# Will this change to a Trainium2 kernel pass its check?

The kernel runs 3 model parts in a row (electra, cnx2, lstm) on the 8 cores of one Trainium2 chip. It is written with Tile and Bass and kept as a source tree under src/, which a build step joins into one file. The check builds it, runs it in the instruction-level simulator with the race detector on, and compares the outputs with a reference. The source before the change passes.

## The change

~~~diff
--- a/src/lstm/chunks.py
+++ b/src/lstm/chunks.py
@@ -12,7 +12,7 @@
         return self.rows == BATCH
     def tile(self, kit, name):
         return kit.tile(f"{name}{self.q}")
-CHUNKS = [Chunk(q, first, steps) for q, (first, steps) in enumerate(((0, 4), (4, 4), (8, 2), (10, 1), (11, 1)))]
-LANDING = (0, 1, 0, 2, 1)
+CHUNKS = [Chunk(q, first, steps) for q, (first, steps) in enumerate(((0, 4), (4, 4), (8, 3), (11, 1)))]
+LANDING = (0, 1, 2, 0)
 PIECES = sorted({c.piece for c in CHUNKS})
 
--- a/src/lstm/leave.py
+++ b/src/lstm/leave.py
@@ -7,9 +7,11 @@
 def total(kit, psum, ex, c):
     nc, parts, y2 = kit.nc, c.parts(kit), c.tile(kit, "y2_")
     ps = psum.tile([P, 512], F32, name="y2_ps", tag="one")
+    out = ps[0 : c.rows, 0:CELLS]
+    nc.tensor.matmul(out, lhsT=kit.tile(f"pick{c.piece}")[:], rhs=kit.norm8[:, 2, :], start=True, stop=False)
     for r in range(8):
-        nc.tensor.matmul(ps[0 : c.rows, 0:CELLS], lhsT=tables.columns_of(kit, c.piece, r), rhs=parts[:, r * CELLS : (r + 1) * CELLS], start=r == 0, stop=r == 7)
-    nc.vector.tensor_tensor(y2[:], ps[0 : c.rows, 0:CELLS], c.tile(kit, "base")[:], ALU.add)
+        nc.tensor.matmul(out, lhsT=tables.columns_of(kit, c.piece, r), rhs=parts[:, r * CELLS : (r + 1) * CELLS], start=False, stop=r == 7)
+    nc.vector.tensor_tensor(y2[:], out, c.tile(kit, "o_in")[:], ALU.add)
     ex.gather((landing(kit, c), y2[:], "R (g i) c -> S (R i) (g c)", dict(i=c.piece)))
 def store(kit, c):
     kit.store(kit.outs[2][c.start : c.start + c.rows, :], landing(kit, c))
--- a/src/lstm/mlp.py
+++ b/src/lstm/mlp.py
@@ -9,18 +9,16 @@
         for k in range(K):
             nc.tensor.matmul(out, lhsT=kit.w_mup[:, k, m * P : (m + 1) * P], rhs=h[:, :, k, :], start=k == 0, stop=k == K - 1)
         nc.scalar.activation(hid[:, m, :], ps[:, 0 : c.rows], ACT.Relu, bias=kit.l_col("b_mup", m), scale=1.0)
-def down(kit, psum, ex, c):
-    (narrow if c.narrow else wide)(kit, psum, ex, c)
-def wide(kit, psum, ex, c):
+def down(kit, psum, ex, c, n):
     nc, hid, part = kit.nc, c.tile(kit, "m_hid"), c.tile(kit, "part_out")
-    for n in range(DIM // WIDTH):
-        ps = psum.tile([P, 512], F32, name="mdown_ps", tag="one")
-        for k in range(KH):
-            nc.tensor.matmul(ps[0 : c.rows, :], lhsT=hid[:, k, :], rhs=kit.w_mdown[:, k, n * WIDTH : (n + 1) * WIDTH], start=k == 0, stop=k == KH - 1)
-        copy = nc.vector.tensor_copy if n % 2 else nc.scalar.copy
-        copy(part[0 : c.rows, n * WIDTH : (n + 1) * WIDTH], ps[0 : c.rows, :])
-    ex.scatter((c.parts(kit), part[0 : c.rows, :], "R (S i) c -> S (R i) c", dict(i=c.piece)))
-def narrow(kit, psum, ex, c):
+    ps = psum.tile([P, 512], F32, name="mdown_ps", tag="one")
+    for k in range(KH):
+        nc.tensor.matmul(ps[0 : c.rows, :], lhsT=hid[:, k, :], rhs=kit.w_mdown[:, k, n * WIDTH : (n + 1) * WIDTH], start=k == 0, stop=k == KH - 1)
+    copy = nc.vector.tensor_copy if n % 2 else nc.scalar.copy
+    copy(part[0 : c.rows, n * WIDTH : (n + 1) * WIDTH], ps[0 : c.rows, :])
+    if n == THIRDS - 1:
+        ex.scatter((c.parts(kit), part[0 : c.rows, :], "R (S i) c -> S (R i) c", dict(i=c.piece)))
+def down_at_once(kit, psum, ex, c):
     nc, hid, part = kit.nc, c.tile(kit, "m_hid"), c.tile(kit, "part_out")
     rows, half = slice(0, THIRDS * BATCH), WIDTH // 2
     for i in range(2):
--- a/src/lstm/norm.py
+++ b/src/lstm/norm.py
@@ -16,7 +16,6 @@
     mid, h = tile("n_mid", CELLS), c.tile(kit, "normed")[:]
     nc.vector.scalar_tensor_tensor(mid, v[:], both[:, 0:1], vectors[:, 0, :], ALU.subtract, ALU.mult)
     nc.vector.scalar_tensor_tensor(h, mid, var, vectors[:, 1, :], ALU.mult, ALU.add)
-    nc.vector.tensor_tensor(c.tile(kit, "base")[:], v[:], vectors[:, 2, :], ALU.add)
 def turned(kit, psum, ex, c):
     nc, n, h, out = kit.nc, c.rows, c.tile(kit, "normed"), c.tile(kit, "hT_out")
     ident = kit.ident[0:n, 0:n]
--- a/src/lstm/pipeline.py
+++ b/src/lstm/pipeline.py
@@ -5,12 +5,12 @@
 GAPS = {
     0: [("fill", 1, 0), ("load", 0)], 1: [("fill", 1, 1), ("load", 1)], 2: [("fill", 2, 0), ("load", 2)], 3: [("fill", 2, 1), ("load", 3)],
     4: [("project", 0), ("load", 4)], 5: [("fill", 3, 0), ("norm", 0), ("load", 5)], 6: [("turn", 0), ("fill", 3, 1), ("load", 6)],
-    7: [("up", 0), ("old", 1, 0)], 8: [("project", 1), ("old", 1, 1)], 9: [("down", 0), ("norm", 1), ("old", 0, 0)],
-    10: [("turn", 1), ("project", 2), ("total", 0), ("old", 0, 1)], 11: [("up", 1), ("project", 3), ("norm", 2)],
+    7: [("up", 0), ("old", 1, 0)], 8: [("project", 1), ("down", 0, 0), ("old", 1, 1)], 9: [("down", 0, 1), ("norm", 1), ("old", 0, 0)],
+    10: [("turn", 1), ("down", 0, 2), ("old", 0, 1)], 11: [("project", 2), ("up", 1)],
 }
 TAIL = [
-    ("turn", 2), ("down", 1), ("norm", 3), ("project", 4), ("store", 0), ("turn", 3), ("up", 2), ("total", 1), ("norm", 4), ("down", 2), ("up", 3),
-    ("down", 3), ("store", 1), ("turn", 4), ("total", 2), ("total", 3), ("store", 2), ("up", 4), ("down", 4), ("total", 4), ("store", 3), ("store", 4),
+    ("norm", 2), ("project", 3), ("down", 1, 0), ("turn", 2), ("down", 1, 1), ("norm", 3), ("down", 1, 2), ("total", 0), ("turn", 3), ("up", 2), ("store", 0),
+    ("down", 2, 0), ("down", 2, 1), ("down", 2, 2), ("up", 3), ("down", 3), ("total", 1), ("store", 1), ("total", 2), ("total", 3), ("store", 2), ("store", 3),
 ]
 class Pipeline:
     def __init__(self, kit, work, psum, ex, stream):
@@ -36,8 +36,8 @@
         norm.turned(self.kit, self.psum, self.ex, CHUNKS[q])
     def up(self, q):
         mlp.up(self.kit, self.psum, CHUNKS[q])
-    def down(self, q):
-        mlp.down(self.kit, self.psum, self.ex, CHUNKS[q])
+    def down(self, q, *third):
+        (mlp.down if third else mlp.down_at_once)(self.kit, self.psum, self.ex, CHUNKS[q], *third)
     def total(self, q):
         leave.total(self.kit, self.psum, self.ex, CHUNKS[q])
     def store(self, q):
--- a/src/lstm/plan.py
+++ b/src/lstm/plan.py
@@ -18,12 +18,12 @@
         Buffer("l_b_o", [1, CELLS], BF, "start", "tail"),
         Buffer("w_mup", [P, K, HID], BF, "enter", "tail"),
         Buffer("w_mdown", [P, KH, DIM], BF, "enter", "tail"),
-        Buffer("norm8", [8, 3, CELLS], BF, "start", "conv1"),
+        Buffer("norm8", [8, 3, CELLS], BF, "start", "tail"),
     ]
     for n in PIECES:
         out += [
-            Buffer(f"pick{n}", [8, 8 * n], BF, "conv1", "conv1"),
-            Buffer(f"vectors{n}", [8 * n, 3, CELLS], BF, "conv1", "tail"),
+            Buffer(f"pick{n}", [8, 8 * n], BF, "conv1", "tail"),
+            Buffer(f"vectors{n}", [8 * n, 2, CELLS], BF, "conv1", "tail"),
             Buffer(f"spread{n}", [8 * n, 15 * n], BF, "conv1", "tail"),
             Buffer(f"mean{n}", [8 * n, 8 * n], F32, "conv1", "tail"),
         ]
@@ -35,7 +35,6 @@
             Buffer(f"o_out{q}", [P, CELLS], F32, "steps", "tail"),
             Buffer(f"normed{q}", [c.rows, CELLS], BF, "steps", "tail"),
             Buffer(f"o_in{q}", [c.rows, CELLS], F32, "start", "tail"),
-            Buffer(f"base{q}", [c.rows, CELLS], F32, "steps", "tail"),
             Buffer(f"y2_{q}", [c.rows, CELLS], BF, "steps", "tail"),
             Buffer(f"hT_out{q}", [P, K, c.piece], BF, "steps", "tail"),
             Buffer(f"hT_in{q}", [P, 8, K, c.piece], BF, "start", "tail"),
--- a/src/lstm/project.py
+++ b/src/lstm/project.py
@@ -1,32 +1,20 @@
-from src.common.kit import ALU, F32, P
+from src.common.kit import F32, P
 from src.lstm.config import BATCH, CELLS, K, THIRDS, state_column
 def run(kit, psum, ex, c):
-    (narrow if c.narrow else wide)(kit, psum, ex, c)
-def state(kit, step, k):
-    col = state_column(k)
-    return kit.trail[:, step, col : col + BATCH]
-def wide(kit, psum, ex, c):
-    out = c.tile(kit, "o_out")[0 : c.rows, :]
+    nc, out, x = kit.nc, c.tile(kit, "o_out"), c.tile(kit, "x_cols")
     ps = psum.tile([P, 512], F32, name="proj_ps", tag="one")
-    rows = [ps[st * BATCH : (st + 1) * BATCH, 0:CELLS] for st in range(c.steps)]
-    for st in range(c.steps):
-        kit.nc.tensor.matmul(rows[st], lhsT=kit.ones_row[:, 0:BATCH], rhs=kit.l_b_o[:], start=True, stop=False)
+    width = CELLS // THIRDS if c.narrow else CELLS
+    tiles = [(c.first, slice(j * width, (j + 1) * width)) for j in range(THIRDS)] if c.narrow else [(c.first + st, slice(0, CELLS)) for st in range(c.steps)]
+    band = lambda i: slice(i * BATCH, (i + 1) * BATCH)
+    all_rows = slice(0, len(tiles) * BATCH)
+    for i, (step, cols) in enumerate(tiles):
+        nc.tensor.matmul(ps[band(i), 0:width], lhsT=kit.ones_row[:, 0:BATCH], rhs=kit.l_b_o[:, cols], start=True, stop=False)
+        nc.tensor.matmul(ps[band(i), 0:width], lhsT=kit.ident[all_rows, band(i)], rhs=x[all_rows, 0:width], start=False, stop=False)
     for k in range(K):
-        for st in range(c.steps):
-            kit.nc.tensor.matmul(rows[st], lhsT=state(kit, c.first + st, k), rhs=kit.l_w_o[:, k, :], start=False, stop=k == K - 1)
-    kit.nc.vector.tensor_tensor(out, ps[0 : c.rows, 0:CELLS], c.tile(kit, "x_cols")[0 : c.rows, :], ALU.add)
-    ex.scatter((c.tile(kit, "o_in")[:], out, "R (S i) c -> S (R i) c", dict(i=c.piece)))
-def narrow(kit, psum, ex, c):
-    n = CELLS // THIRDS
-    part, cols = slice(0, THIRDS * BATCH), [slice(j * n, (j + 1) * n) for j in range(THIRDS)]
-    out, x = c.tile(kit, "o_out")[part, 0:n], c.tile(kit, "x_cols")[part, 0:n]
-    ps = psum.tile([P, 512], F32, name="proj_ps", tag="one")
-    rows = [ps[j * BATCH : (j + 1) * BATCH, 0:n] for j in range(THIRDS)]
-    for j in range(THIRDS):
-        kit.nc.tensor.matmul(rows[j], lhsT=kit.ones_row[:, 0:BATCH], rhs=kit.l_b_o[:, cols[j]], start=True, stop=False)
-    for k in range(K):
-        for j in range(THIRDS):
-            kit.nc.tensor.matmul(rows[j], lhsT=state(kit, c.first, k), rhs=kit.l_w_o[:, k, cols[j]], start=False, stop=k == K - 1)
-    kit.nc.vector.tensor_tensor(out, ps[part, 0:n], x, ALU.add)
-    ex.scatter((c.tile(kit, "o_in")[:], out, "R (n S i) c -> S (R i) (n c)", dict(n=THIRDS, i=c.piece)))
+        for i, (step, cols) in enumerate(tiles):
+            at = state_column(k)
+            nc.tensor.matmul(ps[band(i), 0:width], lhsT=kit.trail[:, step, at : at + BATCH], rhs=kit.l_w_o[:, k, cols], start=False, stop=k == K - 1)
+    nc.scalar.copy(out[all_rows, 0:width], ps[all_rows, 0:width])
+    form, sizes = ("R (n S i) c -> S (R i) (n c)", dict(n=THIRDS, i=c.piece)) if c.narrow else ("R (S i) c -> S (R i) c", dict(i=c.piece))
+    ex.scatter((c.tile(kit, "o_in")[:], out[all_rows, 0:width], form, sizes))
 
--- a/src/lstm/tables.py
+++ b/src/lstm/tables.py
@@ -16,12 +16,10 @@
     nc.tensor.transpose(ps[0:8, 0:m], core[0:m, :], ident)
     nc.vector.tensor_copy(kit.tile(f"pick{n}")[:], ps[0:8, 0:m])
 def vectors(kit, psum, n):
-    m, wide = 8 * n, 2 * CELLS
-    for lo in (0, wide):
-        cols = min(3 * CELLS, lo + wide) - lo
-        ps = psum.tile([P, 512], F32, name="norm8_ps", tag="one")
-        kit.nc.tensor.matmul(ps[0:m, 0:cols], lhsT=kit.tile(f"pick{n}")[:], rhs=kit.norm8[:].rearrange("r v c -> r (v c)")[:, lo : lo + cols], start=True, stop=True)
-        kit.nc.scalar.copy(kit.tile(f"vectors{n}")[:].rearrange("p v c -> p (v c)")[:, lo : lo + cols], ps[0:m, 0:cols])
+    m, cols = 8 * n, 2 * CELLS
+    ps = psum.tile([P, 512], F32, name="norm8_ps", tag="one")
+    kit.nc.tensor.matmul(ps[0:m, 0:cols], lhsT=kit.tile(f"pick{n}")[:], rhs=kit.norm8[:, 0:2, :].rearrange("r v c -> r (v c)"), start=True, stop=True)
+    kit.nc.scalar.copy(kit.tile(f"vectors{n}")[:].rearrange("p v c -> p (v c)"), ps[0:m, 0:cols])
 def columns_of(kit, n, r):
     return kit.tile(f"spread{n}")[:, 7 * n - n * r : 15 * n - n * r]
 
--- a/src/schedule.py
+++ b/src/schedule.py
@@ -59,6 +59,7 @@
     ffn.up(kit, psum)
     taps.build(kit, 0, range(3, 6))
     ffn.down(kit, work, psum)
+    stream.run(cnx2_load.rest(kit))
     electra_out.send(kit, ex)
 def second_layer(kit, ex, work, psum, stream):
     nc = kit.nc
@@ -82,7 +83,7 @@
         warm.spin(kit, psum, 6)
         up.run(kit, work, psum, b)
         stream.hold(kit.tile(f"hid{b}")[0:1, 0, 0:16])
-        stream.run(lstm_load.drive(kit, 3) + lstm_load.projection(kit) if b else lstm_load.drive(kit, 0, 1))
+        stream.run(lstm_load.drive(kit, 2, 3) if b else lstm_load.drive(kit, 0, 1))
         down.partial(kit, work, psum, ex, b)
         if b == 0:
             taps.build(kit, 1, range(3, 5))
@@ -100,7 +101,7 @@
                 cnx2_out.turned(kit, ex, half)
         if b == 0:
             stream.hold(kit.u1[0:1, 5, 0:16])
-            stream.run(cnx2_load.rest(kit) + lstm_load.drive(kit, 2))
+            stream.run(lstm_load.projection(kit))
     cnx2_out.rows(kit, psum, ex)
 def third_layer(kit, ex, work, psum, stream):
     psum.use(gates_a=[0, 1], gates_b=[2, 3], one=[4, 5, 6])
~~~

## Review

Nothing has been printed yet beyond the change itself, which moves loads in src/schedule.py, lengthens buffer lives in src/lstm/plan.py and reorders src/lstm/pipeline.py. Which loads, holds and stages does src/schedule.py issue, and in which order around the moved stream.run lines?

~~~text
$ cat -n src/schedule.py | sed -n '1,80p'
1	from concourse import bass, mybir
2	from src.common import consts, warm, zone
3	from src.common.arena import Arena
4	from src.common.exchange import Exchange
5	from src.common.kit import BF, Kit
6	from src.common.psum import Banks
7	from src.common.stream import Stream
8	from src.electra import attention, ffn, load as electra_load, mix, out as electra_out, plan as electra_plan, qkv
9	from src.cnx2 import down, enter, load as cnx2_load, out as cnx2_out, plan as cnx2_plan, taps, up
10	from src.cnx2.config import BLOCKS, HALO, HALVES, KD, MAIN, WINDOW
11	from src.cnx2.conv import Conv, send
12	from src.lstm import load as lstm_load, plan as lstm_plan, start, tables
13	from src.electra.config import HEAD, OWN
14	from src.lstm import gates
15	from src.lstm.chunks import CHUNKS, LANDING, PIECES
16	from src.lstm.config import DIM, KIN, TRAIL
17	from src.lstm.pipeline import Pipeline
18	ENGINES = {getattr(mybir.EngineType, x) for x in ("PE", "Activation", "DVE", "Pool", "SP")}
19	def run(tc, ins, outs):
20	    kit = Kit(tc, ins, outs)
21	    ex = Exchange(kit, 48)
22	    with tc.tile_pool(name="arena", bufs=1) as pool, tc.tile_pool(name="work", bufs=2) as work, tc.tile_pool(name="banks", bufs=1, space=bass.MemoryType.PSUM) as banks:
23	        kit.sb = Arena(pool, consts.buffers() + electra_plan.buffers() + cnx2_plan.buffers() + lstm_plan.buffers())
24	        psum = Banks(banks)
25	        zone.lay_out(kit, heads=HEAD, own=OWN, blocks=KD * MAIN, width=KD * WINDOW, trail=TRAIL)
26	        ex.landing("zone", "size_in0", "size_in1", "y1T_in")
27	        ex.landing(*[f"part_in{i}" for i in set(LANDING)], *[f"{name}{c.q}" for c in CHUNKS for name in ("o_in", "hT_in")])
28	        ex.landing_in_dram("y0_d", [640, 512], BF)
29	        ex.landing_in_dram("y1_d", [384, 768], BF)
30	        for c in CHUNKS[:-1]:
31	            ex.landing_in_dram(f"y2_d{c.q}", [c.rows, DIM], BF)
32	        with ex.open(), tc.manual_schedule(engines=ENGINES):
33	            stream = Stream(kit)
34	            first_layer(kit, ex, work, psum, stream)
35	            second_layer(kit, ex, work, psum, stream)
36	            third_layer(kit, ex, work, psum, stream)
37	def first_layer(kit, ex, work, psum, stream):
38	    stream.run(electra_load.first(kit))
39	    consts.build(kit)
40	    psum.use(one=[0, 1, 2, 3, 4, 5, 6])
41	    warm.spin(kit, psum, 8)
42	    columns = [electra_load.vectors(kit), cnx2_load.vectors(kit), lstm_load.vectors(kit)]
43	    stream.run(columns[0].loads("act"))
44	    everyones, own = lstm_load.small(kit)
45	    stream.run(columns[1].loads("pool") + columns[2].loads("pool"))
46	    stream.run(electra_load.own_rows(kit) + electra_load.rest(kit) + cnx2_load.gains(kit) + everyones + lstm_load.back(kit, 0, 1))
47	    qkv.run(kit, psum)
48	    psum.use(two=[0, 2], mix=[4], low=[6], high=[7])
49	    attention.run(kit, work, psum)
50	    psum.use(one=[0, 1, 2, 3, 4, 5, 6])
51	    mix.send(kit, ex)
52	    stream.hold(kit.mix_in[0:1, 0, 0:16])
53	    stream.run(electra_load.last(kit) + cnx2_load.first(kit) + own + lstm_load.back(kit, 2, 3))
54	    for c in columns[1:]:
55	        c.turn(psum)
56	    taps.build(kit, 0, range(3))
57	    warm.spin(kit, psum, 6)
58	    mix.run(kit, work, psum)
59	    ffn.up(kit, psum)
60	    taps.build(kit, 0, range(3, 6))
61	    ffn.down(kit, work, psum)
62	    electra_out.send(kit, ex)
63	def second_layer(kit, ex, work, psum, stream):
64	    nc = kit.nc
65	    psum.use(one=[0, 1, 2], sum=[3, 6], two=[4], small=[6])
66	    enter.run(kit, psum)
67	    conv = Conv(kit, psum, 0)
68	    for half in HALVES:
69	        conv.run(half)
70	    for b in range(BLOCKS):
71	        send(kit, work, psum, ex, b, conv)
72	        if b == 0:
73	            enter.residual(kit, 0, kit.taken0, 0, WINDOW, masked=True)
74	            taps.build(kit, 1, range(2))
75	            taps.build(kit, 1, range(2, 3), nc.scalar)
76	        else:
77	            down.keep_full(kit, 0, totals)
78	            enter.residual(kit, 1, [kit.x1_full[:, a, :] for a in range(KD)], HALO, MAIN)
79	            for n in PIECES:
80	                tables.build(kit, work, psum, n)
~~~

The printed part of src/schedule.py shows the buffer plans joined into one Arena at line 23. Which start and end stages does src/lstm/plan.py give the LSTM buffers, landings and per-chunk tiles?

~~~text
$ cat -n src/lstm/plan.py | sed -n '1,70p'
1	from src.common.arena import Buffer
2	from src.common.kit import BF, F32, P
3	from src.lstm.chunks import CHUNKS, LANDING, PIECES
4	from src.lstm.config import BATCH, CELLS, DIM, GATES, HID, K, KH, STEPS, TRAIL, WIDE
5	def buffers():
6	    out = [
7	        Buffer("l_rows", [P, P], BF, "start", "mix"),
8	        Buffer("l_cols", [P, P], F32, "start", "tail"),
9	        Buffer("w_back", [P, K, GATES], BF, "start", "steps"),
10	        Buffer("w_in", [P, K, GATES], BF, "start", "steps"),
11	        Buffer("b_in", [1, GATES], BF, "start", "steps"),
12	        Buffer("h0", [BATCH, DIM], BF, "start", "drive"),
13	        Buffer("c0", [BATCH, CELLS], BF, "start", "drive"),
14	        Buffer("h0T", [P, K, BATCH], BF, "start", "steps"),
15	        Buffer("cell", [P, WIDE], F32, "start", "steps"),
16	        Buffer("zone", [P, STEPS * TRAIL], BF, "start", "tail"),
17	        Buffer("l_w_o", [P, K, CELLS], BF, "enter", "tail"),
18	        Buffer("l_b_o", [1, CELLS], BF, "start", "tail"),
19	        Buffer("w_mup", [P, K, HID], BF, "enter", "tail"),
20	        Buffer("w_mdown", [P, KH, DIM], BF, "enter", "tail"),
21	        Buffer("norm8", [8, 3, CELLS], BF, "start", "conv1"),
22	    ]
23	    for n in PIECES:
24	        out += [
25	            Buffer(f"pick{n}", [8, 8 * n], BF, "conv1", "conv1"),
26	            Buffer(f"vectors{n}", [8 * n, 3, CELLS], BF, "conv1", "tail"),
27	            Buffer(f"spread{n}", [8 * n, 15 * n], BF, "conv1", "tail"),
28	            Buffer(f"mean{n}", [8 * n, 8 * n], F32, "conv1", "tail"),
29	        ]
30	    out += [Buffer(f"part_in{i}", [P, DIM], BF, "start", "tail") for i in set(LANDING)]
31	    for c in CHUNKS:
32	        q = c.q
33	        out += [
34	            Buffer(f"x_cols{q}", [P, CELLS], BF, "drive", "tail"),
35	            Buffer(f"o_out{q}", [P, CELLS], F32, "steps", "tail"),
36	            Buffer(f"normed{q}", [c.rows, CELLS], BF, "steps", "tail"),
37	            Buffer(f"o_in{q}", [c.rows, CELLS], F32, "start", "tail"),
38	            Buffer(f"base{q}", [c.rows, CELLS], F32, "steps", "tail"),
39	            Buffer(f"y2_{q}", [c.rows, CELLS], BF, "steps", "tail"),
40	            Buffer(f"hT_out{q}", [P, K, c.piece], BF, "steps", "tail"),
41	            Buffer(f"hT_in{q}", [P, 8, K, c.piece], BF, "start", "tail"),
42	            Buffer(f"m_hid{q}", [P, KH, c.rows], BF, "steps", "tail"),
43	            Buffer(f"part_out{q}", [P, DIM], BF, "steps", "tail"),
44	        ]
45	    return out
~~~

The plan lines show buffers keyed by stage names and chunk quantities. What do rows, piece, narrow and parts mean for a three-step chunk, and how do the chunks share part_in landings?

~~~text
$ cat -n src/lstm/chunks.py | sed -n '1,30p'
1	from src.lstm.config import BATCH
2	class Chunk:
3	    def __init__(self, q, first, steps):
4	        self.q, self.first, self.steps = q, first, steps
5	        self.rows = steps * BATCH
6	        self.piece = self.rows // 8
7	        self.start = first * BATCH
8	    def parts(self, kit):
9	        return kit.tile(f"part_in{LANDING[self.q]}")[0 : self.rows, :]
10	    @property
11	    def narrow(self):
12	        return self.rows == BATCH
13	    def tile(self, kit, name):
14	        return kit.tile(f"{name}{self.q}")
15	CHUNKS = [Chunk(q, first, steps) for q, (first, steps) in enumerate(((0, 4), (4, 4), (8, 2), (10, 1), (11, 1)))]
16	LANDING = (0, 1, 0, 2, 1)
17	PIECES = sorted({c.piece for c in CHUNKS})
~~~

The moved loads go through stream.run, and in the second layer a stream.hold stands before them. Which queue and which order does src/common/stream.py give them?

~~~text
$ cat -n src/common/stream.py | sed -n '1,60p'
1	RING = 24
2	class Stream:
3	    def __init__(self, kit):
4	        self.kit, self.turn = kit, 0
5	        self.ring = [kit.tc.alloc_semaphore(f"stream{i}") for i in range(RING)]
6	    def load(self, queue, tile, parts):
7	        if queue == "pool":
8	            for dst, src in parts:
9	                self.kit.nc.gpsimd.dma_start(out=dst, in_=src)
10	            return
11	        tc, engine = self.kit.tc, {"sp": self.kit.nc.sync, "act": self.kit.nc.scalar}[queue]
12	        sem = self.ring[self.turn % RING]
13	        self.turn += 1
14	        with tc.tile_critical(name=f"load{self.turn}", done={(sem, 16 * len(parts)): [tile]}):
15	            for dst, src in parts:
16	                engine.dma_start(out=dst, in_=src).then_inc(sem, 16)
17	    def hold(self, sign):
18	        self.kit.nc.sync.dma_start(out=self.kit.held[:], in_=sign)
19	    def run(self, loads):
20	        for queue, tile, parts in loads:
21	            self.load(queue, tile, parts)
~~~

The lines showed that the sp and act loads use 24 semaphores in turn. The plan sizes landings by set(LANDING). How does src/common/exchange.py guard landings and pair semaphores with sends?

~~~text
$ cat -n src/common/exchange.py | sed -n '1,80p'
1	from contextlib import contextmanager
2	from src.common.kit import CORES
3	GROUP = [list(range(CORES))]
4	class Exchange:
5	    def __init__(self, kit, sems):
6	        self.kit, self.count, self.landings, self.cc = kit, sems, [], None
7	    def landing(self, *names):
8	        self.landings += [self.kit.sb[name] for name in names]
9	    def landing_in_dram(self, name, shape, dtype):
10	        self.kit.t[name] = self.kit.nc.dram_tensor(name, shape, dtype)[:, :]
11	        self.landings.append(self.kit.t[name])
12	    @contextmanager
13	    def open(self):
14	        with self.kit.tc.collective(replica_groups=GROUP, shared_outs=[x[:] for x in self.landings], sems=self.count) as cc:
15	            self.cc, self.free = cc, list(cc.sems)
16	            yield
17	    def _send(self, parts, form):
18	        sem, total = self.free.pop(0), 0
19	        for out, src, pattern, *sizes in parts:
20	            total += self.cc.remote_dma_broadcast_einops(out, src, remote_sem=sem, sizes=sizes[0] if sizes else None, **{form: pattern})
21	        self.cc.wait_inc(sem, total, acquire=[part[0] for part in parts])
22	    def gather(self, *parts):
23	        self._send(parts, "repeat")
24	    def scatter(self, *parts):
25	        self._send(parts, "rearrange")
~~~

The norm stage loses its base write. Which tile does src/lstm/norm.py read as v, and is o_in left unmodified for a later read in total?

~~~text
$ cat -n src/lstm/norm.py | sed -n '1,40p'
1	from src.common.kit import ALU, BF, F32, P
2	from src.lstm.config import CELLS, EPS, GROUP
3	def run(kit, work, psum, c):
4	    nc, v, vectors, n = kit.nc, c.tile(kit, "o_in"), kit.tile(f"vectors{c.piece}"), c.rows
5	    tile = lambda name, m: work.tile([P, m], F32, name=name)[0:n, :]
6	    six, mv, both, var = tile("n_stats", 6), tile("n_mv", 2), tile("n_both", 2), tile("n_var", 1)
7	    nc.vector.bn_stats(six, v[:])
8	    nc.vector.bn_aggr(mv, six)
9	    nc.vector.scalar_tensor_tensor(mv[:, 1:2], mv[:, 0:1], mv[:, 0:1], mv[:, 1:2], ALU.mult, ALU.add)
10	    ps = psum.tile([P, 512], F32, name="n_ps", tag="one")
11	    nc.tensor.matmul(ps[0:n, 0:2], lhsT=kit.tile(f"mean{c.piece}")[:], rhs=mv, start=True, stop=True)
12	    nc.vector.tensor_copy(both, ps[0:n, 0:2])
13	    nc.vector.scalar_tensor_tensor(var, both[:, 0:1], both[:, 0:1], both[:, 1:2], ALU.mult, ALU.subtract)
14	    nc.vector.tensor_scalar(var, var, -1.0, EPS, ALU.mult, ALU.add)
15	    nc.gpsimd.tensor_tensor(var, var, kit.minus_half[0:n, :], ALU.pow)
16	    mid, h = tile("n_mid", CELLS), c.tile(kit, "normed")[:]
17	    nc.vector.scalar_tensor_tensor(mid, v[:], both[:, 0:1], vectors[:, 0, :], ALU.subtract, ALU.mult)
18	    nc.vector.scalar_tensor_tensor(h, mid, var, vectors[:, 1, :], ALU.mult, ALU.add)
19	    nc.vector.tensor_tensor(c.tile(kit, "base")[:], v[:], vectors[:, 2, :], ALU.add)
20	def turned(kit, psum, ex, c):
21	    nc, n, h, out = kit.nc, c.rows, c.tile(kit, "normed"), c.tile(kit, "hT_out")
22	    ident = kit.ident[0:n, 0:n]
23	    ps = psum.tile([P, 1024], BF, name="turn_ps", tag="one")
24	    nc.tensor.transpose(ps[:, 0:n], h[:, 0:P], ident)
25	    for half in range(2):
26	        nc.tensor.transpose(ps[half * GROUP : (half + 1) * GROUP, P : P + n], h[:, P:CELLS], ident)
27	    nc.vector.tensor_copy(out[:, 0:8, :].rearrange("p r i -> p (r i)"), ps[:, 0:n])
28	    for half in range(2):
29	        part = slice(half * GROUP, (half + 1) * GROUP)
30	        nc.vector.tensor_copy(out[part, 8:12, :], ps[part, P : P + n].rearrange("p (j h i) -> p j h i", h=2, i=c.piece)[:, :, half, :])
31	    ex.gather((c.tile(kit, "hT_in")[:], out[:], "R p k i -> S p R k i"))
~~~

The change splits down into thirds and keeps the narrow path. Which rows and tiles does src/lstm/mlp.py write, and which form does the narrow path send?

~~~text
$ cat -n src/lstm/mlp.py | sed -n '1,50p'
1	from src.common.kit import ACT, F32, P
2	from src.lstm.config import BATCH, DIM, K, KH, THIRDS
3	WIDTH = 512
4	def up(kit, psum, c):
5	    nc, h, hid = kit.nc, c.tile(kit, "hT_in"), c.tile(kit, "m_hid")
6	    for m in range(KH):
7	        ps = psum.tile([P, 512], F32, name="mup_ps", tag="one")
8	        out = ps[:, 0 : c.rows].rearrange("p (s i) -> p s i", i=c.piece)
9	        for k in range(K):
10	            nc.tensor.matmul(out, lhsT=kit.w_mup[:, k, m * P : (m + 1) * P], rhs=h[:, :, k, :], start=k == 0, stop=k == K - 1)
11	        nc.scalar.activation(hid[:, m, :], ps[:, 0 : c.rows], ACT.Relu, bias=kit.l_col("b_mup", m), scale=1.0)
12	def down(kit, psum, ex, c):
13	    (narrow if c.narrow else wide)(kit, psum, ex, c)
14	def wide(kit, psum, ex, c):
15	    nc, hid, part = kit.nc, c.tile(kit, "m_hid"), c.tile(kit, "part_out")
16	    for n in range(DIM // WIDTH):
17	        ps = psum.tile([P, 512], F32, name="mdown_ps", tag="one")
18	        for k in range(KH):
19	            nc.tensor.matmul(ps[0 : c.rows, :], lhsT=hid[:, k, :], rhs=kit.w_mdown[:, k, n * WIDTH : (n + 1) * WIDTH], start=k == 0, stop=k == KH - 1)
20	        copy = nc.vector.tensor_copy if n % 2 else nc.scalar.copy
21	        copy(part[0 : c.rows, n * WIDTH : (n + 1) * WIDTH], ps[0 : c.rows, :])
22	    ex.scatter((c.parts(kit), part[0 : c.rows, :], "R (S i) c -> S (R i) c", dict(i=c.piece)))
23	def narrow(kit, psum, ex, c):
24	    nc, hid, part = kit.nc, c.tile(kit, "m_hid"), c.tile(kit, "part_out")
25	    rows, half = slice(0, THIRDS * BATCH), WIDTH // 2
26	    for i in range(2):
27	        ps = psum.tile([P, 512], F32, name="mdown_ps", tag="one")
28	        for k in range(KH):
29	            for n in range(THIRDS):
30	                lo = n * WIDTH + i * half
31	                nc.tensor.matmul(ps[n * BATCH : (n + 1) * BATCH, 0:half], lhsT=hid[:, k, :], rhs=kit.w_mdown[:, k, lo : lo + half], start=k == 0, stop=k == KH - 1)
32	        copy = nc.scalar.copy if i else nc.vector.tensor_copy
33	        copy(part[rows, i * half : (i + 1) * half], ps[rows, 0:half])
34	    ex.scatter((c.parts(kit), part[rows, 0:WIDTH], "R (n S i) c -> S (R i) (n c)", dict(n=THIRDS, i=c.piece)))
~~~

Hazards now named: part_in0 shared by chunks 0 and 3, the 24-semaphore load ring after loads moved, 96-row tiles in matmul and scatter, and the ident matmul. The sp and act stream loads pass done counts on a reused semaphore to tc.tile_critical. Where do the library's pages define tile_critical and the handling of done counts?

~~~text
$ grep -rnE 'tile_critical|done=' docs
(library or docs, not printed)
~~~

The grep in docs pointed to lines 118 to 165 of programming-models/02-tile.md for done counts. What do those lines say on sharing one semaphore between sections, and what must each load wait for?

~~~text
$ cat -n docs/trainium-docs/programming-models/02-tile.md | sed -n '118,166p'
(library or docs, not printed)
~~~

The new tables and matmuls use 96 partitions. Which lines of the docs state limits on matmul contraction rows, output partition starts or the PE array tiling?

~~~text
$ grep -rnE '(start|base|first).partition.*(32|64|96)|\b96\b.*(partition|row)|(partition|row)s?.*\b96\b' docs/trainium-docs
(library or docs, not printed)
~~~

For sections with done=, lines 147 and 157 of 02-tile.md have the values of a listed semaphore start at the section's entry and hold this core's increments back until the count of the previous section on that semaphore is reached, which closes the load-ring hazard. The last grep pointed to 01-tensor-engine.md line 431. What does it allow for a 96-row contraction into an output at 32 or 64?

~~~text
$ cat -n docs/trainium-docs/engines/01-tensor-engine.md | sed -n '418,440p'
(library or docs, not printed)
~~~

Line 431 of 01-tensor-engine.md derives the tile position from start partitions, and the lines read name no bar to a 96-row contraction. src/common/consts.py still decides the dtype of ident and ages of its tiles. Does ident reach 128 by 128 in BF, and does a constant die before stage enter?

~~~text
$ cat -n src/common/consts.py | sed -n '1,40p'
1	from concourse.masks import make_identity
2	from src.common.arena import Buffer
3	from src.common.kit import ACT, BF, F32, P
4	def buffers():
5	    return [
6	        Buffer("ident", [P, P], BF, "start", "tail"),
7	        Buffer("ones_row", [1, 512], BF, "start", "tail"),
8	        Buffer("ones_f", [P, P], F32, "start", "tail"),
9	        Buffer("minus_half", [P, 1], F32, "start", "tail"),
10	        Buffer("half", [P, 1], F32, "start", "tail"),
11	        Buffer("spare", [1, 1], F32, "start", "tail"),
12	        Buffer("held", [1, 16], BF, "start", "tail"),
13	        Buffer("zeros", [P, 512], BF, "start", "tail"),
14	    ]
15	def build(kit):
16	    nc = kit.nc
17	    make_identity(nc, kit.ident[:])
18	    for name, value in (("zeros", 0.0), ("ones_row", 1.0), ("ones_f", 1.0), ("minus_half", -0.5), ("half", 0.5)):
19	        nc.vector.memset(kit.tile(name)[:], value)
20	    nc.scalar.activation(kit.spare[:], kit.half[0:1, :], ACT.Exp)
~~~

src/common/consts.py showed ident as P by P in BF and each constant there living from start to tail. The remaining question is the check itself: does the changed kernel build, run without a race and match the reference?

## Verdict

1. The change merges chunks into steps 4, 4, 3, 1, lets chunks 0 and 3 share part_in0, drops base, adds x_cols and norm8 by matmul, splits down, and moves loads.
2. part_in0: formerly chunks 0 and 2 shared it. In the new TAIL, total 0 precedes turn 3. Its PE reads precede the PE transposes of turn 3; hT_in3 gathers from every core (norm.py line 31), and up 3 and down 3 need it. A peer therefore cannot overwrite part_in0 early. This risk weighs most and comes out closed.
3. Load ring: for a semaphore listed in done=, 02-tile.md lines 147 and 157 count from section entry and hold this core's increments until the previous section's count on it is reached, so moved loads do not meet old waits.
4. pick and norm8 now live to tail, so total's read is covered; o_in lives to tail and norm.py reads it without writing.
5. Values: ident (BF, 128 by 128) times x_cols adds the same rows.
6. Ninety-six rows: line 431 of 01-tensor-engine.md derives positions from starts of 0, 32, 64 and 96; einops size limits were not read and stay open.
7. Arena size was not computed; base and one chunk vanish while norm8 lives longer, so it likely fits.

Forecast: passes.

## The check

~~~text
tile_stack_electra_cnx2_lstm.py: 45 modules, 1204 lines
Relative error of output 0 in the simulator: 3.222e-03
Relative error of output 1 in the simulator: 4.461e-03
Relative error of output 2 in the simulator: 5.401e-03
1 passed
~~~

## What the pass rests on

The check passed, with relative errors of 3.222e-03, 4.461e-03 and 5.401e-03 for outputs 0, 1 and 2. The shared part_in0 rests on total 0 standing before turn 3. Which instructions does the wait_inc docstring at tile.py line 727 name as waiting for arrivals?

~~~text
$ cat -n lib/concourse/tile.py | sed -n '727,805p'
(library or docs, not printed)
~~~

How a missing order shows itself depends on the detector. Which lines of the docs say whether it compares orders by recorded happens-before or by simulated times, and for remote writes?

~~~text
$ grep -rnE 'RaceCondition|race detector|happens-before|vector clock' docs
(library or docs, not printed)
~~~

The patch needs exact lines of the changed TAIL. In which order do its lines place total 0, turn 3, up 2 and store 0 in the changed src/lstm/pipeline.py?

~~~text
$ cat -n src/lstm/pipeline.py | sed -n '1,20p'
1	from src.common import warm
2	from src.lstm import gates, leave, load, mlp, norm, project, step
3	from src.lstm.chunks import CHUNKS
4	from src.lstm.config import FILL, STEPS
5	GAPS = {
6	    0: [("fill", 1, 0), ("load", 0)], 1: [("fill", 1, 1), ("load", 1)], 2: [("fill", 2, 0), ("load", 2)], 3: [("fill", 2, 1), ("load", 3)],
7	    4: [("project", 0), ("load", 4)], 5: [("fill", 3, 0), ("norm", 0), ("load", 5)], 6: [("turn", 0), ("fill", 3, 1), ("load", 6)],
8	    7: [("up", 0), ("old", 1, 0)], 8: [("project", 1), ("down", 0, 0), ("old", 1, 1)], 9: [("down", 0, 1), ("norm", 1), ("old", 0, 0)],
9	    10: [("turn", 1), ("down", 0, 2), ("old", 0, 1)], 11: [("project", 2), ("up", 1)],
10	}
11	TAIL = [
12	    ("norm", 2), ("project", 3), ("down", 1, 0), ("turn", 2), ("down", 1, 1), ("norm", 3), ("down", 1, 2), ("total", 0), ("turn", 3), ("up", 2), ("store", 0),
13	    ("down", 2, 0), ("down", 2, 1), ("down", 2, 2), ("up", 3), ("down", 3), ("total", 1), ("store", 1), ("total", 2), ("total", 3), ("store", 2), ("store", 3),
14	]
15	class Pipeline:
16	    def __init__(self, kit, work, psum, ex, stream):
17	        self.kit, self.work, self.psum, self.ex, self.stream = kit, work, psum, ex, stream
18	        self.gates, self.done = {}, 0
19	    def fill(self, q, g):
20	        if q not in self.gates:
~~~

TAIL line 12 showed total 0 directly before turn 3, with down 3 on line 13, and the docstring of wait_inc (tile.py line 727) lists, among what waits for the arrivals, accesses that this core makes afterwards to the buffers in acquire=. Does the check report part_in0 once total 0 stands after turn 3 and up 2?

total 0 reads part_in0 on PE before the PE transposes of turn 3, whose hT_in3 broadcast every core needs for up 3 and down 3. That order is what tells a peer that its chunk 3 scatter may overwrite part_in0. With total 0 after turn 3 and up 2, the broadcast of turn 3 no longer follows those reads, so the peers' remote writes of down 3 and the matmul reads of total 0 have no order between cores, and the race detector should report a data race.

~~~diff
--- a/src/lstm/pipeline.py
+++ b/src/lstm/pipeline.py
@@ -9,7 +9,7 @@
     10: [("turn", 1), ("down", 0, 2), ("old", 0, 1)], 11: [("project", 2), ("up", 1)],
 }
 TAIL = [
-    ("norm", 2), ("project", 3), ("down", 1, 0), ("turn", 2), ("down", 1, 1), ("norm", 3), ("down", 1, 2), ("total", 0), ("turn", 3), ("up", 2), ("store", 0),
+    ("norm", 2), ("project", 3), ("down", 1, 0), ("turn", 2), ("down", 1, 1), ("norm", 3), ("down", 1, 2), ("turn", 3), ("up", 2), ("total", 0), ("store", 0),
     ("down", 2, 0), ("down", 2, 1), ("down", 2, 2), ("up", 3), ("down", 3), ("total", 1), ("store", 1), ("total", 2), ("total", 3), ("store", 2), ("store", 3),
 ]
 class Pipeline:
~~~

The build passes, and the run stops with a RaceCondition on part_in0 between a peer's remote write of chunk 3 from down 3 and the PE matmul read in total 0.

~~~text
tile_stack_electra_cnx2_lstm.py: 45 modules, 1204 lines
E   concourse.bass_interp.WorkerRaceCondition: Worker process crashed during simulation: 1 (exit code 1), 2 (exit code 1), 3 (exit code 1), 4 (exit code 1), 5 (exit code 1), 6 (exit code 1), 7 (exit code 1), 8 (exit code 1)
E   Worker 1 raised bass_rust.RaceCondition: Multi-core race on part_in0_107: prior op issued by core 0, current op issued by core 5 (detected on core 0)
E   WRITE(part_in0_107) without proper synchronization with prior op READ(part_in0_107) which is core 0 PE instruction #3822, but this WRITE is only synchronized with core 0 PE instructions through #3746.
E   Prior Instruction I-3286 :  PE Matmult wait:S[DMAHOSTGEN3_88]>=176 out=[dt.float32@y2_ps_3284_set:[[512, 128], [1, 192]]] in=[dt.bfloat16@part_in0_107_set:[[1536, 128], [1, 192]], dt.bfloat16@spread16_1248_set+112:[[240, 128], [1, 128]]] start_tensor_calc=False stop_tensor_calc=False tile_size=(128, 128) tile_position=(0, 0) ldweights=False  layer=timed_kernel
E   Current Instruction I-3382 :  PL RemoteDMABroadcastHostgenTriggerAnt wait:S[Activation_88]>=144 out=[dt.bfloat16@part_in0_107_set:[[1536, 32], [1, 1536]]] in=[dt.bfloat16@part_out3_3359_set:[[1536, 96], [1, 512]]] contiguous_bytes=1024 remote_sem=140 remote_sem_name=collective_39_88 local_sem_update=SyncUpdate(sync_type='semaphore', id=187, ant_name='DMAHOSTGEN1_88', update_mode='sem-add-imm', update_value=16, update_reg=None) src_stride_d=1048576 src_stride_i=8388608 src_stride_j=262144 dst_stride_s=1048576 dst_stride_i=1024 dst_stride_j=262144 dim_i=3 dim_j=4 dst_shared=False cce=0 cce_dtype=0 replica_group_size=8 port_peer_only=False  layer=timed_kernel
E   Prior READ AP: PhysicalAccessPattern(ap=[[1536, 128], [1, 192]], offset=0, dtype=dt.bfloat16, dynamic_ap_info=None, memref='part_in0_107', memsetref='part_in0_107_set', shape_register=None, bass_ap=None)
E   Current WRITE AP: PhysicalAccessPattern(ap=[[1536, 4], [512, 3], [1, 512]], offset=30720, dtype=dt.bfloat16, dynamic_ap_info=None, memref='part_in0_107', memsetref='part_in0_107_set', shape_register=None, bass_ap=None)
E   Shadow view of prior READ:2213
E   Shadow view of current WRITE:2262
E   Prior Instruction Traceback:
E     File "test_sim_stack_electra_cnx2_lstm.py", line 1161, in test_tile_stack_electra_cnx2_lstm
E       _rtest()
E     File "test_sim_stack_electra_cnx2_lstm.py", line 867, in test_tile_stack_electra_cnx2_lstm
E       _ret = tile_stack_electra_cnx2_lstm_kernel(tc, ins, outs)
E     File "src/main.py:6, in tile_stack_electra_cnx2_lstm_kernel
E       schedule__run(tc, ins, outs)
E     File "src/schedule.py:36, in schedule__run
E       schedule__third_layer(kit, ex, work, psum, stream)
E     File "src/schedule.py:110, in schedule__third_layer
E       lstm_pipeline__Pipeline(kit, work, psum, ex, stream).run()
E     File "src/lstm/pipeline.py:53, in run
E       self.emit(lstm_pipeline__TAIL)
E     File "src/lstm/pipeline.py:56, in emit
E       getattr(self, name)(*args)
E     File "src/lstm/pipeline.py:42, in total
E       lstm_leave__total(self.kit, self.psum, self.ex, lstm_chunks__CHUNKS[q])
E     File "src/lstm/leave.py:13, in lstm_leave__total
E       nc.tensor.matmul(out, lhsT=lstm_tables__columns_of(kit, c.piece, r), rhs=parts[:, r * lstm_config__CELLS : (r + 1) * lstm_config__CELLS], start=False, stop=r == 7)
E   Current Instruction Traceback:
E     File "test_sim_stack_electra_cnx2_lstm.py", line 1161, in test_tile_stack_electra_cnx2_lstm
E       _rtest()
E     File "test_sim_stack_electra_cnx2_lstm.py", line 867, in test_tile_stack_electra_cnx2_lstm
E       _ret = tile_stack_electra_cnx2_lstm_kernel(tc, ins, outs)
E     File "src/main.py:6, in tile_stack_electra_cnx2_lstm_kernel
E       schedule__run(tc, ins, outs)
E     File "src/schedule.py:36, in schedule__run
E       schedule__third_layer(kit, ex, work, psum, stream)
E     File "src/schedule.py:110, in schedule__third_layer
E       lstm_pipeline__Pipeline(kit, work, psum, ex, stream).run()
E     File "src/lstm/pipeline.py:53, in run
...
E       trigger = self.tc.nc.gpsimd.remote_dma_broadcast_einops(
E     File "concourse/bass.py", line 830, in remote_dma_broadcast_einops
E   (The other workers' errors are in this exception's `raised`, and on stderr.)
1 failed
~~~

## Why

In the changed TAIL of src/lstm/pipeline.py, total 0 reads part_in0 on PE before the transposes of turn 3. Turn 3 gathers hT_in3 from every core, and up 3 reads it before down 3 scatters chunk 3 into the same part_in0, so a peer's write follows those reads. With total 0 behind turn 3 and up 2, the run raised RaceCondition: core 5's write was synchronized with core 0's PE only through #3746, while the read was #3822. That run moved total 0 past both items and does not separate them; no run isolated the moved loads, longer buffer lives or 96-row tiles.

In both passing versions, wherever two chunks shared a part_in landing, the earlier chunk's total stood before the later chunk's turn; with total 0 behind turn 3 and up 2, the race detector objected.

Read before the verdict: src/schedule.py:1-80, src/lstm/plan.py:1-70, src/lstm/chunks.py:1-30, src/common/stream.py:1-60, src/common/exchange.py:1-80, src/lstm/norm.py:1-40, src/lstm/mlp.py:1-50, docs/trainium-docs/programming-models/02-tile.md:118-166, docs/trainium-docs/engines/01-tensor-engine.md:418-440, src/common/consts.py:1-40.
